# Will this change to a Trainium2 kernel pass its check?

The kernel runs 3 model parts in a row (switch, bloom560, glmedge) on the 8 cores of one Trainium2 chip. It is written with Tile and Bass and kept as a source tree under src/, which a build step joins into one file. The check builds it, runs it in the instruction-level simulator with the race detector on, and compares the outputs with a reference. The source before the change passes.

## The change

~~~diff
--- a/src/common/exchange.py
+++ b/src/common/exchange.py
@@ -2,32 +2,38 @@
 from concourse.replica_groups import get_cc_xor_peer_info
 from src.common.arena import BF
 from src.common.kernel import CORES
-def exchange(k, parts, **pattern):
-    sent = k.nc.gpsimd.remote_dma_broadcast_local_sem_inc * len(parts)
-    with k.tc.collective(replica_groups=CORES, shared_outs=[out for out, _ in parts], sems=len(parts) + 1) as cc:
+def exchange(k, parts, then=None, moves=(), **pattern):
+    n, sent = len(parts), k.nc.gpsimd.remote_dma_broadcast_local_sem_inc * len(parts)
+    outs = [out for out, _ in parts] + [every for _, every, _ in moves]
+    with k.tc.collective(replica_groups=CORES, shared_outs=outs, sems=n + 1 + len(moves)) as cc:
         for (out, in_), sem in zip(parts, cc.sems):
-            inc = cc.remote_dma_broadcast_einops(out, in_, remote_sem=sem, local_sem=cc.sems[-1], **pattern)
+            inc = cc.remote_dma_broadcast_einops(out, in_, remote_sem=sem, local_sem=cc.sems[n], **pattern)
             cc.wait_inc(sem, inc, acquire=[out])
-        cc.wait_inc(cc.sems[-1], sent, acquire_for_writing=[in_ for _, in_ in parts], block_collective=True)
+        cc.wait_inc(cc.sems[n], sent, acquire_for_writing=[in_ for _, in_ in parts], block_collective=True)
+        if then:
+            then()
+            send_to_rank0(k, cc, moves, cc.sems[n + 1 :])
 def on_rank0(k, work):
     for arm in k.tc.SwitchCoreId([mybir.EngineType.SP], n=128):
         if arm.logical % 8 == 0:
             work()
 def to_rank0(k, moves):
-    tc = k.tc
-    with tc.collective(replica_groups=CORES, shared_outs=[every for _, every, _ in moves], sems=len(moves), stream=moves[0][0].tensor.name) as cc:
-        for arm in tc.SwitchCoreId([mybir.EngineType.Pool], n=128):
-            rank = arm.logical % 8
-            if rank:
-                peer = get_cc_xor_peer_info(arm.logical, rank, node_id_4=arm.node_id_4)
-                route = dict(pid=peer.peer_pid, routing_id=peer.peer_routing_id, dma_engine_mask=peer.peer_dma_mask)
-                for (part, _, place), sem in zip(moves, cc.sems):
-                    cc.remote_dma(place(rank), part, remote_sem=sem, **route)
-                continue
+    with k.tc.collective(replica_groups=CORES, shared_outs=[every for _, every, _ in moves], sems=len(moves), stream=moves[0][0].tensor.name) as cc:
+        send_to_rank0(k, cc, moves, cc.sems, barrier=True)
+def send_to_rank0(k, cc, moves, sems, barrier=False):
+    for arm in k.tc.SwitchCoreId([mybir.EngineType.Pool], n=128):
+        rank = arm.logical % 8
+        if rank:
+            peer = get_cc_xor_peer_info(arm.logical, rank, node_id_4=arm.node_id_4)
+            route = dict(pid=peer.peer_pid, routing_id=peer.peer_routing_id, dma_engine_mask=peer.peer_dma_mask)
+            for (part, _, place), sem in zip(moves, sems):
+                cc.remote_dma(place(rank), part, remote_sem=sem, **route)
+            continue
+        if barrier:
             cc.wait_entry_barrier(synchronizes=[])
-            masks = [get_cc_xor_peer_info(arm.logical ^ r, r, node_id_4=arm.node_id_4).peer_dma_mask for r in range(1, 8)]
-            for (_, every, _), sem in zip(moves, cc.sems):
-                cc.wait_inc(sem, sum(mask.bit_count() for mask in masks), acquire=[every])
+        masks = [get_cc_xor_peer_info(arm.logical ^ r, r, node_id_4=arm.node_id_4).peer_dma_mask for r in range(1, 8)]
+        for (_, every, _), sem in zip(moves, sems):
+            cc.wait_inc(sem, sum(mask.bit_count() for mask in masks), acquire=[every])
 class Rows:
     def __init__(self, k, tile, out):
         self.k, self.tile = k, tile
@@ -47,9 +53,9 @@
     def own(self):
         for tile, _, cols in self.tiles:
             self.k.nc.scalar.dma_start(out=self.out[0:16, cols], in_=tile[0:16, :])
-    def send(self):
+    def moves(self):
         place = lambda every: lambda rank: every[16 * rank : 16 * rank + 16, :]
-        to_rank0(self.k, [(tile[0:16, :], every[:, :], place(every)) for tile, every, _ in self.tiles])
+        return [(tile[0:16, :], every[:, :], place(every)) for tile, every, _ in self.tiles]
     def store(self):
         for _, every, cols in self.tiles:
             self.k.nc.sync.dma_start(out=self.out[16:, cols], in_=every[16:, :])
--- a/src/common/stream.py
+++ b/src/common/stream.py
@@ -1,4 +1,4 @@
-RING = 16
+RING = 8
 class Stream:
     def __init__(self, tc):
         self.queue = tc.nc.sync
--- a/src/glmedge/front.py
+++ b/src/glmedge/front.py
@@ -17,17 +17,18 @@
     one = dve(v.tensor_copy(a.y1b[:, lo:mid], a.ps[:, lo:mid]))
     finished(k, dve, "y1b")
     dve.wait(v, one)
-    first = dve(mean_square(nc, v, a.junk3[:], a.y1b[:, lo:mid], R, a.r3[:, 0:1]))
+    dve.wait(v, dve(mean_square(nc, v, a.junk3[:], a.y1b[:, lo:mid], R, a.r3[:, 0:1])))
+    first = dve(v.tensor_scalar(a.r3[:, 0:1], a.r3[:, 0:1], EPS, None, op0=ALU.add))
     beside()
-    dve.wait(v, first)
     pe.wait(s, done[1])
-    act.wait(v, act(mean_square(nc, s, a.gate3[:, 0:512], a.ps[:, mid:hi], R, a.r3[:, 1:2])))
-    total = dve(v.tensor_scalar(a.r3[:, 0:1], a.r3[:, 0:1], a.r3[:, 1:2], EPS, op0=ALU.add, op1=ALU.add))
+    squared = act(mean_square(nc, s, a.gate3[:, 0:512], a.ps[:, mid:hi], R, a.r3[:, 1:2]))
+    act.wait(v, squared)
     two = dve(v.tensor_copy(a.y1b[:, mid:hi], a.ps[:, mid:hi]))
     finished(k, dve, "y1b")
-    dve.wait(s, total)
-    act.wait(s, act(s.activation(a.r3[:, 0:1], a.r3[:, 0:1], ACTF.Ln)))
-    rstd = act(s.activation(a.r3[:, 0:1], a.r3[:, 0:1], ACTF.Exp, scale=-0.5))
+    act.wait(s, squared)
+    dve.wait(s, first)
+    act.wait(s, act(s.activation(a.r3[:, 1:2], a.r3[:, 1:2], ACTF.Ln, bias=a.r3[:, 0:1])))
+    rstd = act(s.activation(a.r3[:, 0:1], a.r3[:, 1:2], ACTF.Exp, scale=-0.5))
     dve.wait(v, two)
     return rstd
 def scale(k, rstd):
--- a/src/schedule.py
+++ b/src/schedule.py
@@ -30,9 +30,7 @@
         y1.send()
         glm.feed(k)
         on_rank0(k, lambda: (y1.own(), y1.store()))
-        exchange(k, [(a.parts3_0[:], a.part3_0[:]), (a.parts3_1[:], a.part3_1[:])], rearrange="R (S j) f -> S (R j) f", sizes=dict(j=16))
-        glm.finish(k)
-        y2.own()
-        y2.send()
+        parts = [(a.parts3_0[:], a.part3_0[:]), (a.parts3_1[:], a.part3_1[:])]
+        exchange(k, parts, lambda: (glm.finish(k), y2.own()), y2.moves(), rearrange="R (S j) f -> S (R j) f", sizes=dict(j=16))
         on_rank0(k, y2.store)
 
--- a/src/switch/outproj.py
+++ b/src/switch/outproj.py
@@ -21,10 +21,13 @@
     for i, (lo, hi) in enumerate(WIDE):
         pe.wait(s, ticks[i])
         squared = act(mean_square(nc, s, a.junk_s[:, lo:hi], a.ps[:, lo:hi], D, a.rr[:, i : i + 1]))
-    act.wait(v, squared)
-    dve.wait(s, dve(v.tensor_scalar(a.rr[:, 0:1], a.rr[:, 0:1], a.rr[:, 1:2], EPS, op0=ALU.add, op1=ALU.add)))
-    act.wait(s, act(s.activation(a.rr[:, 0:1], a.rr[:, 0:1], ACTF.Ln)))
-    rstd = act(s.activation(a.rr[:, 0:1], a.rr[:, 0:1], ACTF.Exp, scale=-0.5))
+        if i == 0:
+            act.wait(v, squared)
+            first = dve(v.tensor_scalar(a.rr[:, 0:1], a.rr[:, 0:1], EPS, None, op0=ALU.add))
+    act.wait(s, squared)
+    dve.wait(s, first)
+    act.wait(s, act(s.activation(a.rr[:, 1:2], a.rr[:, 1:2], ACTF.Ln, bias=a.rr[:, 0:1])))
+    rstd = act(s.activation(a.rr[:, 0:1], a.rr[:, 1:2], ACTF.Exp, scale=-0.5))
     warm(k, 6, 6)
     act.wait(v, rstd)
     act.wait(s, rstd)
@@ -37,5 +40,4 @@
             rows = a.ps[:, 1024 * (h + 1) + lo : 1024 * (h + 1) + hi]
             pe.wait(eng, pe(nc.tensor.matmul(rows, a.sel[:, h, :], a.h1[:, lo:hi], start=True, stop=True)))
             c(copy(a.sent[:, h, lo:hi], rows))
-    warm(k, 6, 9)
 
--- a/src/switch/route.py
+++ b/src/switch/route.py
@@ -9,6 +9,7 @@
     st.load(a.gown, a.gown[:], src(g, k.pid_sp * 256, (2048, 4), (8, 32), (1, 8)))
 def masks(k):
     nc, a, v, dve, ps = k.nc, k.a, k.nc.vector, k.dve, k.a.bank(7)
+    warm(k, 6, 1)
     v.tensor_copy(a.gownf[:], a.gown[:])
     v.tensor_scalar(a.mall[:], a.gall[:], 0.0, None, op0=ALU.not_equal)
     dve.wait(v, dve(v.tensor_scalar(a.counti[:, 1:2], a.counti[:, 0:1], 2, 7, op0=ALU.logical_shift_right, op1=ALU.bitwise_and)))
@@ -18,7 +19,6 @@
     v.tensor_copy(a.mine[:, 0:1], a.sums[:, bass.ds(k.pid, 1)])
     dve.wait(v, dve(v.tensor_scalar(a.owner[:], a.count[:, 0:8].unsqueeze(2).broadcast_to([128, 8, 16]), a.core[:], None, op0=ALU.is_equal)))
     dve.wait(nc.tensor, dve(v.tensor_tensor(a.split[:], a.owner[:, :, 0:8], a.sums[:].unsqueeze(1).broadcast_to([128, 8, 8]), op=ALU.mult)))
-    warm(k, 6, 2)
     nc.tensor.matmul(ps[:, 0:8], a.below[:], a.mown[:], start=True, stop=True)
     nc.tensor.matmul(ps[:, 16:17], a.owner[:].rearrange("p d j -> p (d j)"), a.mine[:, 0:1], start=True, stop=True)
     k.pe.wait(v, k.pe(nc.tensor.matmul(ps[0:1, 64:128], a.ones[:, 0:1], a.split[:].rearrange("p r c -> p (r c)"), start=True, stop=True)))
--- a/src/switch/sections.py
+++ b/src/switch/sections.py
@@ -109,15 +109,16 @@
         outproj.begin(k)
         touch(k, pe="wo1", act="sent", dve="h1", bank=6, spare=5)
         warm(k, 6, 2)
-        ticks = outproj.project(k)
-        outproj.select(k, ticks)
+        constants.build_rows(k)
+        route.gated(k)
+        k.dve(k.nc.vector.tensor_copy(a.gm1f[:], a.gm1[:]))
+        ready = route.receiver(k)
+        outproj.select(k, outproj.project(k))
         finished(k, k.act, "sent")
         finished(k, k.dve, "sent")
         resume(k)
-        constants.build_rows(k)
-        route.gated(k)
-        k.dve(k.nc.vector.tensor_copy(a.gm1f[:], a.gm1[:]))
-        route.turn(k, route.receiver(k))
+        route.turn(k, ready)
+        warm(k, 5, 8)
 def expert(k):
     nc, a = k.nc, k.a
     with section(
~~~

## Review

The diff moves build_rows, gated and receiver in src/switch/sections.py ahead of outproj.project and outproj.select and leaves turn after resume, so the order of DVE work in that section changes. Which calls surround the hunk at line 109, and what do begin, touch, finished and resume stand between in this section?

~~~text
$ cat -n src/switch/sections.py | sed -n '60,135p'
60	        first_q = qkv.project(k, qkv.Q, 0, x)
61	        x.square(6)
62	        x.square(7)
63	        x.rstd(3)
64	        for i in range(4, 8):
65	            x.scale(i)
66	            if i % 2:
67	                x.turn(i // 2)
68	        k.dve.wait(nc.gpsimd, k.dve.n)
69	        ones = k.pool(nc.gpsimd.memset(a.v1[:, :, :, 64:65], 1.0))
70	        late = constants.build(k)
71	        zeros = k.pool(nc.gpsimd.memset(a.mix1[:], 0.0))
72	        bloom_load.load_qkv(k, prepare.zero(k))
73	        bloom_load.load_vectors(k)
74	        columns.load_turned(k)
75	        bloom_load.load_up(k, (0,))
76	        keys = [qkv.keys(k, 0, first_k, on_act=True)]
77	        for b in range(3):
78	            x.out(1, b)
79	        landed(nc.tensor, got_w[qkv.V])
80	        keys[0][0].wait(nc.tensor, keys[0][1])
81	        qkv.project_v(k, 0, x, range(2))
82	        second_k = qkv.project(k, qkv.K, 1, x)
83	        queries = qkv.queries(k, 0, first_q, on_act=True)
84	        k.dve.wait(nc.vector, sides)
85	        own = qkv.own(k, 0, queries)
86	        first_v = qkv.project_v(k, 0, x, range(2, 4))
87	        keys.append(qkv.keys(k, 1, second_k, on_act=True))
88	        first_v = qkv.values(k, 0, first_v, ones)
89	        for ticket in got_b:
90	            nc.vector.wait_ge(*ticket)
91	        k.pool.wait(nc.vector, zeros)
92	        k.pool.wait(nc.scalar, zeros)
93	        k.pool.wait(nc.tensor, late)
94	        attention.Attention(k, x, ones, {0: [*keys, (k.dve, own)], 1: [(k.act, first_v)]}).run()
95	def dispatch(k):
96	    a = k.a
97	    with section(
98	        k, "switch_dispatch",
99	        pe="ps ident selg compact xo got1 wo1 sel h1 zeros below mown owner mine ones split blocks nrowb",
100	        act="ps zeros junk_s rr h1",
101	        dve="ps gown gownf mown rank sel pos16 selg gall mall sums mine core owner split nrow nrowb cnt ncmax row16 same16 counti gm1 gm1f val compact count comb expand h1 rr",
102	    ):
103	        rest(k, "mix1")
104	        bloom_load.load_up(k, (1,))
105	        bloom_load.load_out_projection(k, (0,))
106	        route.masks(k)
107	        route.sender(k)
108	        finished(k, k.dve, "flag")
109	        outproj.begin(k)
110	        touch(k, pe="wo1", act="sent", dve="h1", bank=6, spare=5)
111	        warm(k, 6, 2)
112	        ticks = outproj.project(k)
113	        outproj.select(k, ticks)
114	        finished(k, k.act, "sent")
115	        finished(k, k.dve, "sent")
116	        resume(k)
117	        constants.build_rows(k)
118	        route.gated(k)
119	        k.dve(k.nc.vector.tensor_copy(a.gm1f[:], a.gm1[:]))
120	        route.turn(k, route.receiver(k))
121	def expert(k):
122	    nc, a = k.nc, k.a
123	    with section(
124	        k, "switch_experts",
125	        pe="ps sent_in compact hc w_e_gate w_e_up hid1 w_e_down expand eo zeros",
126	        act="ps zeros gm1f hc relu1 eo back wraw2 ga2f wqkv2",
127	        dve="ps gm1f hc relu1 hid1 eo back alibi2 slope2 ga2 gx2 gm2 bm2 ga2f gx2f gm2f bm2f wqkv2 wext2",
128	        pool="hid1 alibi2",
129	    ):
130	        touch(k, pe="compact", act="hc relu1", dve="hid1")
131	        warm(k, 5, 5)
132	        tail = k.pool(nc.gpsimd.memset(a.hid1[:, :, experts.SLOTS :], 0.0))
133	        got_down = load.load_expert(k, "down")
134	        bloom_load.load_out_projection(k, (1,))
135	        bloom_load.load_up(k, (3, 4, 5, 6))
~~~

Lines 97 to 120 show the old order: project, select, two finished marks, resume, then build_rows, gated, gm1f, receiver and turn. The diff splits receiver from turn and hoists receiver before project. Which tiles, PSUM columns of a bank and waits do route.receiver, route.gated and route.turn use in src/switch/route.py?

~~~text
$ cat -n src/switch/route.py | sed -n '1,80p'
1	import concourse.bass as bass
2	from src.common.arena import BF
3	from src.common.kernel import ALU, AX, src
4	from src.common.warm import warm
5	from src.switch.config import SLOTS, WINDOW
6	def load_gates(k):
7	    g, st, a = k.ins["switch_gates"], k.stream, k.a
8	    st.load(a.gall, a.gall[:], g[:, :].rearrange("(p i) c -> p i c", i=8))
9	    st.load(a.gown, a.gown[:], src(g, k.pid_sp * 256, (2048, 4), (8, 32), (1, 8)))
10	def masks(k):
11	    nc, a, v, dve, ps = k.nc, k.a, k.nc.vector, k.dve, k.a.bank(7)
12	    v.tensor_copy(a.gownf[:], a.gown[:])
13	    v.tensor_scalar(a.mall[:], a.gall[:], 0.0, None, op0=ALU.not_equal)
14	    dve.wait(v, dve(v.tensor_scalar(a.counti[:, 1:2], a.counti[:, 0:1], 2, 7, op0=ALU.logical_shift_right, op1=ALU.bitwise_and)))
15	    v.tensor_copy(a.core[:], a.counti[:, 1:2])
16	    v.tensor_scalar(a.mown[:], a.gown[:], 0.0, None, op0=ALU.not_equal)
17	    dve.wait(v, dve(v.tensor_reduce(a.sums[:], a.mall[:].rearrange("p i c -> p c i"), axis=AX.X, op=ALU.add)))
18	    v.tensor_copy(a.mine[:, 0:1], a.sums[:, bass.ds(k.pid, 1)])
19	    dve.wait(v, dve(v.tensor_scalar(a.owner[:], a.count[:, 0:8].unsqueeze(2).broadcast_to([128, 8, 16]), a.core[:], None, op0=ALU.is_equal)))
20	    dve.wait(nc.tensor, dve(v.tensor_tensor(a.split[:], a.owner[:, :, 0:8], a.sums[:].unsqueeze(1).broadcast_to([128, 8, 8]), op=ALU.mult)))
21	    warm(k, 6, 2)
22	    nc.tensor.matmul(ps[:, 0:8], a.below[:], a.mown[:], start=True, stop=True)
23	    nc.tensor.matmul(ps[:, 16:17], a.owner[:].rearrange("p d j -> p (d j)"), a.mine[:, 0:1], start=True, stop=True)
24	    k.pe.wait(v, k.pe(nc.tensor.matmul(ps[0:1, 64:128], a.ones[:, 0:1], a.split[:].rearrange("p r c -> p (r c)"), start=True, stop=True)))
25	def sender(k):
26	    nc, a, v, dve, pe, ps = k.nc, k.a, k.nc.vector, k.dve, k.pe, k.a.bank(7)
27	    warm(k, 6, 3)
28	    dve(v.tensor_copy(a.nrowb[:, 0:1], ps[:, 16:17]))
29	    v.tensor_copy(a.nrow[:, 0:1], ps[:, 16:17])
30	    v.tensor_copy(a.cnt[0:1, :], ps[0:1, 64:128])
31	    ranks = dve(v.scalar_tensor_tensor(a.rank[:], ps[:, 0:8], 1.0, a.mown[:], op0=ALU.add, op1=ALU.mult))
32	    dve.wait(nc.tensor, ranks)
33	    before = pe(nc.tensor.matmul(ps[:, 17:18], a.blocks[:], a.nrowb[:, 0:1], start=True, stop=True))
34	    dve.wait(v, ranks)
35	    dve.wait(v, dve(v.tensor_scalar(a.rank[:], a.rank[:], -1.0, None, op0=ALU.add)))
36	    wide = lambda x: x.unsqueeze(2).broadcast_to([128, 8, 16])
37	    for h in range(2):
38	        sel, pos = a.sel[:, h, :].rearrange("p (c j) -> p c j", c=8), a.pos16[:, h, :].unsqueeze(1).broadcast_to([128, 8, 16])
39	        last = v.tensor_tensor(sel, wide(a.rank[:]), pos, op=ALU.is_equal)
40	    dve(last)
41	    pe.wait(v, before)
42	    v.tensor_copy(a.nrow[:, 1:2], ps[:, 17:18])
43	    overflow(k)
44	def gated(k):
45	    a, v = k.a, k.nc.vector
46	    for h in range(2):
47	        sel, selg = (x[:, h, :].rearrange("p (c j) -> p c j", c=8) for x in (a.sel, a.selg))
48	        last = v.tensor_tensor(selg, sel, a.gown[:].unsqueeze(2).broadcast_to([128, 8, 16]), op=ALU.mult)
49	    return k.dve(last)
50	def receiver(k):
51	    a, v, dve = k.a, k.nc.vector, k.dve
52	    dve.wait(v, dve.n)
53	    v.tensor_scalar(a.val[:, 0, :], a.row16[:], a.nrow[:, 0:1], None, op0=ALU.is_lt)
54	    dve.wait(v, dve(v.tensor_scalar(a.val[:, 1, :], a.row16[:], a.nrow[:, 1:2], 1.0, op0=ALU.add, op1=ALU.add)))
55	    dve.wait(v, dve(v.tensor_tensor(a.val[:, 0, :], a.val[:, 0, :], a.val[:, 1, :], op=ALU.mult)))
56	    dve.wait(v, dve(v.tensor_scalar(a.val[:, 0, :], a.val[:, 0, :], -1.0, None, op0=ALU.add)))
57	    v.tensor_scalar(a.compact[:, 0, :], a.count[:], a.val[:, 0, 0:1], None, op0=ALU.is_equal)
58	    return dve(v.tensor_scalar(a.compact[:, 1, :], a.count[:], a.val[:, 0, 1:2], None, op0=ALU.is_equal))
59	def overflow(k):
60	    a, v, dve = k.a, k.nc.vector, k.dve
61	    one = lambda i: a.ncmax[0:1, i : i + 1]
62	    v.tensor_reduce(one(9), a.cnt[0:1, :], axis=AX.X, op=ALU.max)
63	    dve.wait(v, dve(v.tensor_reduce(a.ncmax[0:1, 0:8], a.cnt[0:1, :].rearrange("p (r c) -> p c r", c=8), axis=AX.X, op=ALU.add)))
64	    dve.wait(v, dve(v.tensor_reduce(one(8), a.ncmax[0:1, 0:8], axis=AX.X, op=ALU.max)))
65	    dve.wait(v, dve(v.tensor_scalar(one(8), one(8), float(SLOTS), None, op0=ALU.is_gt)))
66	    dve.wait(v, dve(v.tensor_scalar(one(9), one(9), float(WINDOW), None, op0=ALU.is_gt)))
67	    dve.wait(v, dve(v.tensor_tensor(one(10), one(8), one(9), op=ALU.max)))
68	    dve(v.tensor_copy(a.flag[0:1, 0:1], one(10)))
69	def turn(k, ready):
70	    nc, a, v = k.nc, k.a, k.nc.vector
71	    bank = a.bank(7, dtype=BF)
72	    k.dve.wait(nc.tensor, ready)
73	    for h in range(2):
74	        nc.tensor.transpose(bank[:, 128 * h : 128 * h + 128], a.selg[:, h, :], a.ident[:])
75	        for s in range(2):
76	            last = nc.tensor.transpose(bank[:, 256 + 256 * s + 128 * h : 384 + 256 * s + 128 * h], a.compact[:, h, 128 * s : 128 * s + 128], a.ident[:])
77	    k.pe.wait(v, k.pe(last))
78	    v.tensor_copy(a.comb[:].rearrange("p h t -> p (h t)"), bank[:, 0:256])
79	    k.dve(v.tensor_copy(a.expand[:].rearrange("p s h t -> p (s h t)"), bank[:, 256:768]))
~~~

Lines 44 to 79 show that receiver begins with a wait for dve.n and writes val and compact, gated writes selg from sel, and turn writes bank 7 after a wait on ready. The diff edits src/switch/outproj.py beside them. Which waits stand in project and select, which PSUM columns do they use, and which wait covers rr?

~~~text
$ cat -n src/switch/outproj.py | sed -n '1,45p'
1	from src.common.arena import BF
2	from src.common.kernel import ACTF, ALU
3	from src.common.norm import mean_square
4	from src.common.warm import warm
5	from src.switch.config import D, EPS
6	WIDE = ((0, 512), (512, 768))
7	def begin(k):
8	    for lo, hi in WIDE:
9	        k.nc.tensor.matmul(k.a.ps[:, lo:hi], k.a.ident[:], k.a.xo[:, lo:hi], start=True, stop=False)
10	def project(k):
11	    nc, a = k.nc, k.a
12	    ticks = []
13	    for lo, hi in WIDE:
14	        for r in range(8):
15	            last = nc.tensor.matmul(a.ps[:, lo:hi], a.got1[:, r, :], a.wo1[:, r, lo:hi], start=False, stop=r == 7)
16	        ticks.append(k.pe(last))
17	    return ticks
18	def select(k, ticks):
19	    nc, a, pe, act, dve = k.nc, k.a, k.pe, k.act, k.dve
20	    v, s = nc.vector, nc.scalar
21	    for i, (lo, hi) in enumerate(WIDE):
22	        pe.wait(s, ticks[i])
23	        squared = act(mean_square(nc, s, a.junk_s[:, lo:hi], a.ps[:, lo:hi], D, a.rr[:, i : i + 1]))
24	    act.wait(v, squared)
25	    dve.wait(s, dve(v.tensor_scalar(a.rr[:, 0:1], a.rr[:, 0:1], a.rr[:, 1:2], EPS, op0=ALU.add, op1=ALU.add)))
26	    act.wait(s, act(s.activation(a.rr[:, 0:1], a.rr[:, 0:1], ACTF.Ln)))
27	    rstd = act(s.activation(a.rr[:, 0:1], a.rr[:, 0:1], ACTF.Exp, scale=-0.5))
28	    warm(k, 6, 6)
29	    act.wait(v, rstd)
30	    act.wait(s, rstd)
31	    wide = dve(v.tensor_scalar_mul(a.h1[:, 0:512], a.ps[:, 0:512], a.rr[:, 0:1]))
32	    act.wait(nc.tensor, act(s.activation(a.h1[:, 512:D], a.ps[:, 512:D], ACTF.Copy, scale=a.rr[:, 0:1])))
33	    for lo, hi in WIDE[::-1]:
34	        if lo == 0:
35	            dve.wait(nc.tensor, wide)
36	        for h, eng, c, copy in ((1, v, dve, v.tensor_copy), (0, s, act, s.copy)):
37	            rows = a.ps[:, 1024 * (h + 1) + lo : 1024 * (h + 1) + hi]
38	            pe.wait(eng, pe(nc.tensor.matmul(rows, a.sel[:, h, :], a.h1[:, lo:hi], start=True, stop=True)))
39	            c(copy(a.sent[:, h, lo:hi], rows))
40	    warm(k, 6, 9)
~~~

The diff moves the warm in masks to its head with a count of 1 instead of 2, drops the last warm of select, and adds one on bank 5 after turn. Where in src/ are the helpers warm, finished, touch, rest, resume, bank, mean_square and section defined, and where is the wait method of the counters defined?

~~~text
$ grep -rnE 'def (warm|finished|touch|rest|resume|bank|mean_square|section|landed|wait|__call__)\b|^class ' src
src/bloom560/attention.py:3:class Attention(Units):
src/bloom560/qkv.py:5:class Projection:
src/switch/front.py:11:class Tokens:
src/switch/front.py:14:    def wait(self, engine, *key):
src/switch/attention.py:4:class Attention(Units):
src/switch/attention.py:52:class Shifted:
src/common/norm.py:6:def mean_square(nc, engine, junk, x, n, out):
src/common/warm.py:2:def warm(k, bank, n):
src/common/warm.py:6:def touch(k, pe="", act="", dve="", bank=7, spare=6):
src/common/arena.py:14:class Arena:
src/common/arena.py:31:    def bank(self, b, n=1, dtype=F32):
src/common/stream.py:2:class Stream:
src/common/stream.py:19:def landed(engine, *tickets):
src/common/stream.py:22:def rest(k, name):
src/common/stream.py:24:def resume(k):
src/common/order.py:2:class Counter:
src/common/order.py:6:    def __call__(self, ins, by=1):
src/common/order.py:10:    def wait(self, engine, tick):
src/common/order.py:16:def finished(k, counter, *names):
src/common/order.py:19:def section(k, name, **uses):
src/common/exchange.py:31:class Rows:
src/common/exchange.py:44:class Blocks:
src/common/softmax.py:14:class Units:
src/common/softmax.py:19:    def wait(self, engine, *key):
src/common/kernel.py:7:class Kernel:
src/build.py:43:class Module:
src/glmedge/mlp.py:7:class Fold:
~~~

Lines 33 to 39 of src/switch/outproj.py put sent's h=1 rows at columns 2048 plus lo, so 2560 to 2816 for lo 512, and the class and helper grep put warm and touch in src/common/warm.py. The diff adds warm on bank 5 after turn, with ready taken before select. Which columns and which tile does warm write, and does it wait?

~~~text
$ cat -n src/common/warm.py | sed -n '1,40p'
1	from src.common.kernel import ACTF
2	def warm(k, bank, n):
3	    out = k.a.bank(bank) if isinstance(bank, int) else bank
4	    for _ in range(n):
5	        k.nc.tensor.matmul(out, k.a.zeros[:, 0:128], k.a.zeros[:], start=True, stop=True)
6	def touch(k, pe="", act="", dve="", bank=7, spare=6):
7	    nc, column = k.nc, k.a.first_column
8	    for name in pe.split():
9	        nc.tensor.matmul(k.a.bank(bank)[0:1, 0:1], column(name), k.a.zeros[:, 0:1], start=True, stop=True)
10	    for names, eng, c, row in ((act, nc.scalar, k.act, 0), (dve, nc.vector, k.dve, 32)):
11	        cells = [column(name) for name in names.split()] + [k.a.bank(spare)[row : row + 1, 0:1]]
12	        for cell in cells:
13	            rows = slice(0, 128) if cell.shape[0] == 128 else slice(row, row + 1)
14	            last = eng.activation(cell, k.a.zeros[rows, 0:1], ACTF.Copy) if eng is nc.scalar else eng.memset(cell, 0.0)
15	        c.wait(eng, c(last))
16	    return k.dve.n
~~~

Lines 2 to 5 of src/common/warm.py show that warm issues bare matmuls on nc.tensor into k.a.bank(bank) with no wait of its own. The helper grep put bank at src/common/arena.py line 31. Which ps columns does bank 5 cover, and how are tiles placed in the arena?

~~~text
$ cat -n src/common/arena.py | sed -n '1,60p'
1	from concourse import mybir
2	BF, F32, I32 = mybir.dt.bfloat16, mybir.dt.float32, mybir.dt.int32
3	SIZE = {BF: 2, F32: 4, I32: 4}
4	BYTES = 210_944
5	W0 = 0
6	WD2, WU2, WO2, WQ2 = 0, 65_536, 131_072, 147_456
7	A0 = 158_208
8	C0 = 206_848
9	def nbytes(free, dtype):
10	    n = SIZE[dtype]
11	    for x in free:
12	        n *= x
13	    return n
14	class Arena:
15	    def __init__(self, tc, *plans):
16	        nc = tc.nc
17	        nc.alloc_sbuf_tensor("arena", [128, BYTES], mybir.dt.uint8)
18	        base = nc.sbuf_base - BYTES
19	        self.plan = {}
20	        for plan in plans:
21	            for name, (offset, free, dtype) in plan.items():
22	                assert name not in self.plan and offset % 32 == 0 and offset + nbytes(free, dtype) <= BYTES, name
23	                self.plan[name] = (offset, free, dtype)
24	                setattr(self, name, nc.alloc_sbuf_tensor_at(name, [128, *free], dtype, offset=base + offset))
25	        self.ps = nc.alloc_psum_tensor("ps", [128, 4096], F32)
26	    def first_column(self, name):
27	        column = getattr(self, name)[:]
28	        while len(column.shape) > 2:
29	            column = column[:, 0]
30	        return column[:, 0:1]
31	    def bank(self, b, n=1, dtype=F32):
32	        view = self.ps[:, 512 * b : 512 * (b + n)]
33	        return view if dtype == F32 else view.bitcast(dtype)
34	def stack(base, *items, end=BYTES):
35	    plan, at = {}, base
36	    for name, free, dtype in items:
37	        plan[name] = (at, free, dtype)
38	        at += -(-nbytes(free, dtype) // 32) * 32
39	    assert at <= end, (items[-1][0], at, end)
40	    return plan
~~~

Lines 31 to 33 of src/common/arena.py put bank 5 at columns 2560 to 3072, which holds sent's h=1 source rows 2560 to 2816. Open hazards: PE overwriting them before DVE copies them, the shorter RING, the merged collective without its barrier, and y2 tiles held during glm.finish. Does Counter, finished or section in src/common/order.py give PE a wait on DVE?

~~~text
$ cat -n src/common/order.py | sed -n '1,60p'
1	from contextlib import contextmanager
2	class Counter:
3	    def __init__(self, tc, name, engine):
4	        self.sem, self.engine, self.n = tc.alloc_semaphore(name), engine, 0
5	        self.seen = {}
6	    def __call__(self, ins, by=1):
7	        ins.then_inc(self.sem, by)
8	        self.n += by
9	        return self.n
10	    def wait(self, engine, tick):
11	        if tick > self.seen.get(engine, 0):
12	            engine.wait_ge(self.sem, tick)
13	            self.seen[engine] = tick
14	    def reset(self):
15	        self.n, self.seen = 0, {}
16	def finished(k, counter, *names):
17	    k.early.setdefault((counter.sem, counter.n), []).extend(getattr(k.a, x)[:] for x in names)
18	@contextmanager
19	def section(k, name, **uses):
20	    counters = dict(pe=k.pe, act=k.act, dve=k.dve, pool=k.pool)
21	    for c in counters.values():
22	        c.reset()
23	    k.stream.reset()
24	    k.early, done = {}, {}
25	    with k.tc.tile_critical(name=name, done=done):
26	        yield
27	        for which, names in uses.items():
28	            c = counters[which]
29	            assert c.n, (name, which)
30	            done.setdefault((c.sem, c.n), []).extend(getattr(k.a, x)[:] for x in names.split())
31	        for key, tensors in (*k.early.items(), *k.stream.done.items()):
32	            done.setdefault(key, []).extend(tensors)
~~~

Lines 10 to 32 of src/common/order.py show that a Counter issues its wait_ge where its wait is called, unless that engine has already waited for a tick at least as late, that finished records done entries, and that section resets the counters and the stream, opens tile_critical and records done entries; nothing read so far makes PE wait for the bank 5 copy before the added warm. RING falls from 16 to 8: what does src/common/stream.py do with RING, and can a load wait on one whose consumer lies behind it?

~~~text
$ cat -n src/common/stream.py | sed -n '1,50p'
1	RING = 16
2	class Stream:
3	    def __init__(self, tc):
4	        self.queue = tc.nc.sync
5	        self.ring = [tc.alloc_semaphore(f"load{i}") for i in range(RING)]
6	        self.next, self.counts, self.done = 0, [0] * RING, {}
7	    def reset(self):
8	        self.counts, self.done = [0] * RING, {}
9	    def load(self, tensor, out, in_):
10	        i = self.next
11	        self.next = (i + 1) % RING
12	        sem = self.ring[i]
13	        if self.counts[i]:
14	            self.queue.wait_ge(sem, self.counts[i])
15	        self.queue.dma_start(out=out, in_=in_).then_inc(sem, 16)
16	        self.counts[i] += 16
17	        self.done.setdefault((sem, self.counts[i]), []).append(tensor[:])
18	        return sem, self.counts[i]
19	def landed(engine, *tickets):
20	    for sem, count in tickets:
21	        engine.wait_ge(sem, count)
22	def rest(k, name):
23	    k.stream.load(getattr(k.a, name), k.a.first_column(name)[0:1, :], k.ins["bloom560_b_o"][0:1].unsqueeze(0))
24	def resume(k):
25	    k.act.wait(k.stream.queue, k.act.n)
26	    k.dve.wait(k.stream.queue, k.dve.n)
~~~

Lines 12 to 17 of src/common/stream.py make a reused ring semaphore wait for the earlier DMA on it, not for a consumer, so RING 8 can delay loads but opens no circular wait and keeps one load per count. The diff also merges exchange, glm.finish and y2 sending in src/schedule.py: which collectives and sections stand around it, and in which order?

~~~text
$ cat -n src/schedule.py | sed -n '1,40p'
1	from src.bloom560 import sections as bloom
2	from src.common.exchange import Blocks, Rows, exchange, on_rank0
3	from src.glmedge import sections as glm
4	from src.switch import sections as switch
5	from src.switch.fallback import fallback, read_flag
6	HEADS, ROWS = "R p S t -> S p R t", "R (S j) a f -> S (R j) a f"
7	def run(k):
8	    a = k.a
9	    y0, y1 = Rows(k, a.y0b, k.outs[0]), Rows(k, a.y1b, k.outs[1])
10	    y2 = Blocks(k, [(a.y2_0, a.y2all_0, slice(0, 1024)), (a.y2_1, a.y2all_1, slice(1024, 2048))], k.outs[2])
11	    with k.tc.manual_schedule():
12	        switch.attend(k)
13	        exchange(k, [(a.got1[:], a.mix1[:])], rearrange=HEADS)
14	        switch.dispatch(k)
15	        exchange(k, [(a.sent_in[:], a.sent[:])], rearrange=ROWS, sizes=dict(j=16))
16	        flag = read_flag(k)
17	        switch.expert(k)
18	        exchange(k, [(a.back_in[:], a.back[:])], rearrange=ROWS, sizes=dict(j=16))
19	        fallback(k, flag)
20	        bloom.begin(k)
21	        halves = enumerate((a.zall2_0, a.zall2_1))
22	        exchange(k, [(out[:].rearrange("p r k t -> p r (k t)"), a.z2t[:, c, :, :].rearrange("p k t -> p (k t)")) for c, out in halves], repeat="R p f -> S p R f")
23	        bloom.attend(k)
24	        y0.own()
25	        exchange(k, [(a.got2[:], a.mix2[:])], rearrange=HEADS)
26	        y0.send()
27	        bloom.feed(k)
28	        on_rank0(k, y0.store)
29	        exchange(k, [(a.x4n[:], a.z4[1:32:2, :])], repeat="R j f -> S (R j) f")
30	        y1.send()
31	        glm.feed(k)
32	        on_rank0(k, lambda: (y1.own(), y1.store()))
33	        exchange(k, [(a.parts3_0[:], a.part3_0[:]), (a.parts3_1[:], a.part3_1[:])], rearrange="R (S j) f -> S (R j) f", sizes=dict(j=16))
34	        glm.finish(k)
35	        y2.own()
36	        y2.send()
37	        on_rank0(k, y2.store)
~~~

Lines 33 to 37 of src/schedule.py show that y2all was claimed after glm.finish, while the diff claims it before, so an overlap of y2all with a tile glm.finish uses would matter. Receiver reads row16 and follows build_rows in both versions. Where are y2all_0, y2all_1, parts3, and the finish and build_rows bodies placed and used, and who writes row16?

~~~text
$ grep -rnE 'y2all|y2_[01]|parts3_|junk3|part3_|def (finish|build_rows)|row16|same16|def combine|A0,|C0,|r3"' src
src/bloom560/sections.py:74:        finished(k, k.dve, *"ps st2 mv2 shift2 z3 h3t gm2f bm2f junk3 r3 strip3 w3g z4".split())
src/bloom560/plan.py:1:from src.common.arena import A0, BF, F32, W0, WD2, WO2, WQ2, WU2, stack
src/bloom560/plan.py:11:        A0,
src/switch/sections.py:101:        dve="ps gown gownf mown rank sel pos16 selg gall mall sums mine core owner split nrow nrowb cnt ncmax row16 same16 counti gm1 gm1f val compact count comb expand h1 rr",
src/switch/route.py:53:    v.tensor_scalar(a.val[:, 0, :], a.row16[:], a.nrow[:, 0:1], None, op0=ALU.is_lt)
src/switch/route.py:54:    dve.wait(v, dve(v.tensor_scalar(a.val[:, 1, :], a.row16[:], a.nrow[:, 1:2], 1.0, op0=ALU.add, op1=ALU.add)))
src/switch/plan.py:1:from src.common.arena import A0, BF, F32, I32, WD2, WU2, stack
src/switch/plan.py:11:    **stack(A0, ("x1all", [8, 768], BF), ("h1t", [6, 1024], BF)),
src/switch/plan.py:12:    **stack(A0, ("s1", [2, 1024], F32), ("p1", [2, 1024], BF), ("nat1", [4, 64], BF)),
src/switch/plan.py:23:        A0,
src/switch/plan.py:41:    ("row16", [2], F32),
src/switch/combine.py:2:def combine(k):
src/schedule.py:10:    y2 = Blocks(k, [(a.y2_0, a.y2all_0, slice(0, 1024)), (a.y2_1, a.y2all_1, slice(1024, 2048))], k.outs[2])
src/schedule.py:33:        exchange(k, [(a.parts3_0[:], a.part3_0[:]), (a.parts3_1[:], a.part3_1[:])], rearrange="R (S j) f -> S (R j) f", sizes=dict(j=16))
src/common/order.py:16:def finished(k, counter, *names):
src/common/constants.py:2:from src.common.arena import BF, C0, F32, stack
src/common/constants.py:6:    C0,
src/common/constants.py:16:    ("same16", [16], BF),
src/common/constants.py:51:def build_rows(k):
src/common/constants.py:54:    dve.wait(v, dve(v.tensor_copy(a.row16[:, 0:1], a.counti[:, 0:1])))
src/common/constants.py:55:    v.tensor_scalar(a.same16[:], a.count[:, 0:16], a.row16[:, 0:1], None, op0=ALU.is_equal)
src/common/constants.py:56:    return dve(v.tensor_scalar(a.row16[:, 1:2], a.row16[:, 0:1], 16.0, None, op0=ALU.add))
src/glmedge/sections.py:8:        act="ps zeros gate3 part3_1 x4",
src/glmedge/sections.py:9:        dve="ps gate3 hid3 part3_1",
src/glmedge/sections.py:12:        touched = touch(k, pe="w3g own3 y1b", act="x4 gate3", dve="part3_0", spare=4)
src/glmedge/sections.py:19:def finish(k):
src/glmedge/sections.py:20:    with section(k, "glm_sum", pe="ps same16 parts3_0 parts3_1 zeros", act="ps zeros y2_1", dve="ps y2_1"):
src/glmedge/sections.py:21:        touch(k, pe="same16", dve="y2_0", spare=4)
src/glmedge/sections.py:24:        finished(k, k.act, "y2_0")
src/glmedge/sections.py:25:        finished(k, k.dve, "y2_0")
src/glmedge/mlp.py:71:        c(copy((a.part3_1 if n // 2 else a.part3_0)[:, 512 * (n % 2) : 512 * (n % 2) + 512], a.bank(BANKS[n])))
src/glmedge/mlp.py:73:            finished(k, k.act, "part3_0")
src/glmedge/mlp.py:74:            finished(k, k.dve, "part3_0")
src/glmedge/mlp.py:77:    parts, y2 = ((a.parts3_0, a.y2_0), (a.parts3_1, a.y2_1))[half]
src/glmedge/mlp.py:80:        tick = pe(nc.tensor.matmul(out, a.same16[:], parts[:, cols], start=True, stop=True))
src/glmedge/front.py:20:    first = dve(mean_square(nc, v, a.junk3[:], a.y1b[:, lo:mid], R, a.r3[:, 0:1]))
src/glmedge/plan.py:1:from src.common.arena import A0, BF, F32, WO2, WU2, stack
src/glmedge/plan.py:5:    **stack(A0 + 22_016, ("part3_0", [1024], BF), ("part3_1", [1024], BF), ("parts3_0", [1024], BF), ("parts3_1", [1024], BF)),
src/glmedge/plan.py:7:    **stack(WU2 + 24_576, ("y2all_0", [1024], BF), ("y2all_1", [1024], BF), ("y2_0", [1024], BF), ("y2_1", [1024], BF)),
src/glmedge/plan.py:8:    **stack(A0 + 30_208, ("hid3", [6, 128], BF), ("gate3", [768], F32), ("x4", [8, 128], BF), ("junk3", [512], BF), end=A0 + 38_400),
(41 lines in all)
~~~

Arena plans place y2all_0, y2all_1, y2_0 and y2_1 from WU2 + 24,576 without overlap and parts3_0 and parts3_1 from A0 + 26,112, behind part3_0 and part3_1; row16 is written by DVE in build_rows, and receiver's wait for dve.n covers it. Still open: the merged collective drops wait_entry_barrier. Where do the libraries define that barrier, and which checks mention it?

~~~text
$ grep -rnE 'wait_entry_barrier|block_collective|_entered_barrier|barrier_waited|def wait_inc|def remote_dma' lib/concourse
(library or docs, not printed)
~~~

The grep in lib/concourse pointed to tile.py, where lines 1404 to 1424 record barrier waits per path and site, and line 2564 asserts that some path waited. The merged collective's rank 0 arm drops its explicit wait. Do the lines around 1404 let a barrier wait made ahead of the switch, such as a broadcast's, stand for the arms?

~~~text
$ cat -n lib/concourse/tile.py | sed -n '1372,1440p'
(library or docs, not printed)
~~~

Lines 1404 to 1424 of tile.py note a collective's barrier wait once per basic block and keep account of whether all arms of a switch waited. The broadcast's wait ahead of the switch likely satisfies the check at 2564, whose body was not read, so that hazard stays open. The weightiest one is bank 5: does the check report PE's added warm against DVE's copy into sent?

## Verdict

1. The change takes receiver's tick before outproj.select and adds warm(k, 5, 8) after turn.
2. Bank 5 is ps columns 2560 to 3072 (arena.py:32). In select, h=1 with lo=512 puts its matmul at 2560 to 2816, and DVE copies that to sent (outproj.py:36-39).
3. Before, receiver followed the copies on DVE, so turn's k.dve.wait(nc.tensor, ready) held PE behind them (route.py:72).
4. Now ready precedes wide, for which PE already waited (outproj.py:35); Counter.wait skips such a tick (order.py:11). Wide precedes the bank 5 copy. Turn's later wait is DVE's on PE, and warm has no wait (warm.py:4-5). PE may overwrite bank 5 while DVE reads it.
5. RING 8: a reused semaphore waits for its earlier DMA (stream.py:13-14), not for a consumer. Closed.
6. Norms: Ln follows squared and first, Exp follows Ln, in the diff's own waits. Closed on those lines.
7. Receiver waits for dve.n, which covers row16 from build_rows (route.py:52, constants.py:56). Closed.
8. y2all and y2 are stacked apart at WU2 + 24,576; parts3_0 and parts3_1 lie from A0 + 26,112 (glmedge/plan.py:5-7). Overlap in finish is closed for these tiles.
9. The dropped explicit barrier stays open: the broadcast ahead of the switch likely stands for it (tile.py:1404-1424).
10. Bank 5 weighs most: unordered DVE read and PE write.

Forecast: data race.

## The check

~~~text
tile_stack_switch_bloom560_glmedge.py: 40 modules, 1762 lines
E   concourse.bass_interp.WorkerRaceCondition: Worker process crashed during simulation: 1 (exit code 1), 2 (exit code 1), 3 (exit code 1), 4 (exit code 1), 5 (exit code 1), 6 (exit code 1), 7 (exit code 1), 8 (exit code 1)
E   Worker 1 raised bass_rust.PsumBankConflict: PSUM bank conflict (core 0): PE WRITE(ps) and the earlier DVE READ(ps) both use PSUM bank 5, partitions 0-31, and nothing orders them: the earlier instruction is DVE instruction #113 and engine PE is only synchronized with DVE instructions through #112. Two engines may not access one 2048-byte PSUM bank within the same 32-partition quadrant at the same time, reads included and whether or not their bytes overlap (here partitions 0-127 on DVE and 0-127 on PE): the bank is one single-ported RAM per partition and the hardware does not arbitrate. On trn2 the NEFF runs to completion and NRT reports TRAINIUM_NC_ERROR_TYPE_PSUM_COLLISION (NRT_EXEC_COMPLETED_WITH_ERR, code 1004), a colliding read can return corrupted data and a colliding Activation or DVE write is mostly dropped; measured for every pairing of a PE write, an Activation read or write and a DVE read or write in one block, clean across quadrants and across banks. Order the two with a semaphore wait, or put them on different banks. (neuron-cc's scheduler fences such pairs, in a pass 
E   Prior Instruction I-1221 : DVE TensorCopy wait:S[pe]>=60 out=[dt.bfloat16@timed_kernel/sent_140_set+1280:[[1536, 128], [1, 256]]] in=[dt.float32@ps_set+2560:[[4096, 128], [1, 256]]]  update:S[dve]++1 layer=timed_kernel
E   Current Instruction I-1243 :  PE Matmult out=[dt.float32@ps_set+2560:[[4096, 128], [1, 512]]] in=[dt.bfloat16@timed_kernel/zeros_106_set:[[512, 128], [1, 512]], dt.bfloat16@timed_kernel/zeros_106_set:[[512, 128], [1, 128]]] start_tensor_calc=True stop_tensor_calc=True tile_size=(128, 128) tile_position=(0, 0)  layer=timed_kernel
E   Prior READ AP: PhysicalAccessPattern(ap=[[4096, 128], [1, 256]], offset=2560, dtype=dt.float32, dynamic_ap_info=None, memref='ps', memsetref='ps_set', shape_register=None, bass_ap=None)
E   Current WRITE AP: PhysicalAccessPattern(ap=[[4096, 128], [1, 512]], offset=2560, dtype=dt.float32, dynamic_ap_info=None, memref='ps', memsetref='ps_set', shape_register=None, bass_ap=None)
E   Prior Instruction Traceback:
E     File "test_sim_stack_switch_bloom560_glmedge.py", line 1161, in test_tile_stack_switch_bloom560_glmedge
E       _rtest()
E     File "test_sim_stack_switch_bloom560_glmedge.py", line 867, in test_tile_stack_switch_bloom560_glmedge
E       _ret = tile_stack_switch_bloom560_glmedge_kernel(tc, ins, outs)
E     File "src/main.py:29, in tile_stack_switch_bloom560_glmedge_kernel
E       schedule__run(k)
E     File "src/schedule.py:14, in schedule__run
E       switch_sections__dispatch(k)
E     File "src/switch/sections.py:116, in switch_sections__dispatch
E       switch_outproj__select(k, switch_outproj__project(k))
E     File "src/switch/outproj.py:42, in switch_outproj__select
E       c(copy(a.sent[:, h, lo:hi], rows))
E   Current Instruction Traceback:
E     File "test_sim_stack_switch_bloom560_glmedge.py", line 1161, in test_tile_stack_switch_bloom560_glmedge
E       _rtest()
E     File "test_sim_stack_switch_bloom560_glmedge.py", line 867, in test_tile_stack_switch_bloom560_glmedge
E       _ret = tile_stack_switch_bloom560_glmedge_kernel(tc, ins, outs)
E     File "src/main.py:29, in tile_stack_switch_bloom560_glmedge_kernel
E       schedule__run(k)
E     File "src/schedule.py:14, in schedule__run
E       switch_sections__dispatch(k)
E     File "src/switch/sections.py:121, in switch_sections__dispatch
E       common_warm__warm(k, 5, 8)
E     File "src/common/warm.py:5, in common_warm__warm
E       k.nc.tensor.matmul(out, k.a.zeros[:, 0:128], k.a.zeros[:], start=True, stop=True)
E   (The other workers' errors are in this exception's `raised`, and on stderr.)
1 failed
~~~

## Finding the cause

The output showed that PE's warm on bank 5 met DVE's copy from columns 2560 to 2816, with PE synchronised with DVE through instruction #112 and not #113. A cure may use a bank that PE already holds, or a wait. Which banks do the other warm and touch lines, and spare writes, use near dispatch and expert?

~~~text
$ grep -rnE 'warm\(|touch\(|spare|bank\(|a\.ps\[' src/switch
src/switch/experts.py:8:        outs = {t: a.bank(bank)[:, 256 * (t % 2) : 256 * (t % 2) + SLOTS] for t in tiles}
src/switch/experts.py:27:        out, cols = a.bank((5, 6, 4, 7)[m % 4]), slice(m, None, FT)
src/switch/experts.py:48:        first, second = a.bank(low)[:, 0 : hi - lo], a.bank(high)[:, 0 : hi - lo]
src/switch/experts.py:69:            out = a.bank(banks[h])[:, (hi - lo) * h * (lo > 0) : (hi - lo) * (h * (lo > 0) + 1)]
src/switch/experts.py:77:            k.act(nc.scalar.copy(a.back[:, :, lo:hi], a.bank(3).rearrange("p (h f) -> p h f", h=2)))
src/switch/fallback.py:8:    turned = a.bank(2, dtype=BF)[:, 0:768]
src/switch/fallback.py:15:    nc, a, ins, out = k.nc, k.a, k.ins, k.a.bank(3)
src/switch/fallback.py:26:        y = a.ps[:, 2048 + lo : 2048 + hi]
src/switch/fallback.py:35:            nc.tensor.matmul(a.ps[:, lo:hi], a.ident[:], a.fterm[:, i, lo:hi], start=False, stop=i == 1, skip_group_check=True)
src/switch/sections.py:22:        warm(k, 3, 10)
src/switch/sections.py:110:        touch(k, pe="wo1", act="sent", dve="h1", bank=6, spare=5)
src/switch/sections.py:111:        warm(k, 6, 2)
src/switch/sections.py:121:        warm(k, 5, 8)
src/switch/sections.py:131:        touch(k, pe="compact", act="hc relu1", dve="hid1")
src/switch/sections.py:132:        warm(k, 5, 5)
src/switch/route.py:11:    nc, a, v, dve, ps = k.nc, k.a, k.nc.vector, k.dve, k.a.bank(7)
src/switch/route.py:12:    warm(k, 6, 1)
src/switch/route.py:26:    nc, a, v, dve, pe, ps = k.nc, k.a, k.nc.vector, k.dve, k.pe, k.a.bank(7)
src/switch/route.py:27:    warm(k, 6, 3)
src/switch/route.py:71:    bank = a.bank(7, dtype=BF)
src/switch/front.py:44:                last = nc.tensor.transpose(a.bank(TURNED[c // 2], dtype=BF)[:, at : at + 128], a.x1all[:, i, c::KT], a.ident[:])
src/switch/front.py:52:            out, in_, g = a.h1t[:, c, 512 * n : 512 * n + 512], a.bank(TURNED[b], dtype=BF)[:, 512 * (c % 2) :][:, 0:512], a.ga1f[:, c : c + 1]
src/switch/outproj.py:9:        k.nc.tensor.matmul(k.a.ps[:, lo:hi], k.a.ident[:], k.a.xo[:, lo:hi], start=True, stop=False)
src/switch/outproj.py:15:            last = nc.tensor.matmul(a.ps[:, lo:hi], a.got1[:, r, :], a.wo1[:, r, lo:hi], start=False, stop=r == 7)
src/switch/outproj.py:23:        squared = act(mean_square(nc, s, a.junk_s[:, lo:hi], a.ps[:, lo:hi], D, a.rr[:, i : i + 1]))
src/switch/outproj.py:31:    warm(k, 6, 6)
src/switch/outproj.py:34:    wide = dve(v.tensor_scalar_mul(a.h1[:, 0:512], a.ps[:, 0:512], a.rr[:, 0:1]))
src/switch/outproj.py:35:    act.wait(nc.tensor, act(s.activation(a.h1[:, 512:D], a.ps[:, 512:D], ACTF.Copy, scale=a.rr[:, 0:1])))
src/switch/outproj.py:40:            rows = a.ps[:, 1024 * (h + 1) + lo : 1024 * (h + 1) + hi]
src/switch/combine.py:7:            last = nc.tensor.matmul(a.ps[:, lo:hi], a.comb[:, h, :], a.back_in[:, h, lo:hi], start=False, stop=h == 1, skip_group_check=True)
src/switch/qkv.py:19:        last = nc.tensor.matmul(a.bank({Q: 6, K: 2}[m] + n), heads(k, m, t), a.h1t[:, t, 512 * n : 512 * n + 512], start=t == 0, stop=t == KT - 1)
src/switch/qkv.py:22:    nc, out, in_ = k.nc, tiles(k.a.k1[:, 512 * n : 512 * n + 512]), natural(k.a.bank(2 + n))
src/switch/qkv.py:27:    nc, out, in_ = k.nc, tiles(k.a.qf1[:, 512 * n : 512 * n + 512], back=True), natural(k.a.bank(6 + n))
src/switch/qkv.py:44:            last = nc.tensor.matmul(a.bank(VALUES[n])[:, 128 * i : 128 * i + 128], a.h1t[:, t, at : at + 128], heads(k, V, t), start=t == 0, stop=t == KT - 1)
src/switch/qkv.py:50:    v = a.bank(VALUES[n]).rearrange("p (i c) -> p i c", i=4)
~~~

In dispatch the printed lines have bank 6 written by PE alone (the touch at line 110 and the warms), and turn uses bank 7; expert's touch at line 131 uses the default spare 6. The try here is a wait. A wait on sent's DVE tick keeps the transposes early and bank 5 in place. Does the check pass with that wait?

The message names a PE write to PSUM bank 5 (I-1243, warm(k, 5, 8) at src/switch/sections.py:121) against an earlier DVE read (I-1221, the sent copy from column 2560, src/switch/outproj.py:42), with PE synchronised through DVE #112 and the copy being #113. The last PE wait on DVE is for wide, which precedes that copy. The diff takes receiver's tick before outproj.select, so ready is older than wide and the wait in turn is skipped by Counter.wait; before, receiver followed the copies and that wait covered them. The added warm on bank 5 then had no order with the copy. The cure takes DVE's tick after the sent copies and makes PE wait for it after the transposes, ahead of warm.

~~~diff
--- a/src/switch/sections.py
+++ b/src/switch/sections.py
@@ -117,7 +117,9 @@
         finished(k, k.act, "sent")
         finished(k, k.dve, "sent")
         resume(k)
+        sent = k.dve.n
         route.turn(k, ready)
+        k.dve.wait(k.nc.tensor, sent)
         warm(k, 5, 8)
 def expert(k):
     nc, a = k.nc, k.a
~~~

The bank 5 conflict should be gone, since PE waits for the DVE tick that follows both sent copies before warm writes the bank. The check likely passes; the merged y2 collective without its explicit entry barrier remains the least certain part.

~~~text
tile_stack_switch_bloom560_glmedge.py: 40 modules, 1764 lines
Relative error of output 0 in the simulator: 4.139e-03
Relative error of output 1 in the simulator: 6.875e-03
Relative error of output 2 in the simulator: 7.987e-03
1 passed
~~~

The fix was run again with one part left out at a time (lines of the changed kernel):
- src/switch/sections.py:120: needed; without it: E   NameError: name 'sent' is not defined
- src/switch/sections.py:121: needed; without it: E   concourse.bass_interp.WorkerRaceCondition: Worker process crashed during simulation: 1 (exit code 1), 2 (exit code 1), 3 (exit code 1), 4 (exit code 1), 5 (exit code 1), 6 (exit code 1), 7 (exit c

## Why

In src/switch/sections.py the change calls route.receiver before outproj.select and adds warm(k, 5, 8) after route.turn. The tick ready precedes select's DVE copies into sent, one of which reads PSUM bank 5 from column 2560. The wait in turn no longer covers that copy, and warm has no wait of its own. The changed kernel's run reported PE's write to bank 5 against that read, with PE synchronised with DVE through #112 and the copy being #113. With a PE wait for the last sent copy's DVE tick the check passed; without it, WorkerRaceCondition came back. Neither the earlier receiver nor the added warm was reverted alone. In these runs, PE's warm on bank 5 held where PE had waited for a DVE tick at or after the copy, and failed where its latest DVE wait was older.

Read before the verdict: src/switch/sections.py:60-135, src/switch/route.py:1-80, src/switch/outproj.py:1-45, src/common/warm.py:1-40, src/common/arena.py:1-60, src/common/order.py:1-60, src/common/stream.py:1-50, src/schedule.py:1-40, lib/concourse/tile.py:1372-1440.
